# Will this change to a Trainium2 kernel pass its check?

The kernel runs 3 model parts in a row (whispe, codegen350, persimmon) on the 8 cores of one Trainium2 chip. It is written with Tile and Bass and kept as a source tree under src/, which a build step joins into one file. The check builds it, runs it in the instruction-level simulator with the race detector on, and compares the outputs with a reference. The source before the change passes.

## The change

~~~diff
--- a/src/common/finish.py
+++ b/src/common/finish.py
@@ -19,11 +19,12 @@
 def copy_rows(k, out, pair, rows):
     k.nc.vector.tensor_copy(out=out[rows, :WIDE], in_=pair[0][rows, 0, :])
     k.nc.scalar.copy(out=out[rows, WIDE:], in_=pair[1][rows, 0, :])
-def store(k, box, out, first, tiles, after=None):
+def store(k, box, out, first, tiles, after=None, last=False):
     view = out.rearrange("(j r t) c -> j t r c", r=8, t=SLICE)
     for i in range(tiles):
         rows = box[:, i * SLICE : (i + 1) * SLICE, :].rearrange("r t c -> t r c")
-        dma = k.nc.sync.dma_start(out=view[first + i], in_=rows, max_dma_last_dim=ROW)
+        queue = (k.nc.sync, k.nc.scalar)[i % 2 if last else 0]
+        dma = queue.dma_start(out=view[first + i], in_=rows, max_dma_last_dim=ROW)
         if after is not None:
             behind(k, dma, after, "keeps the queues free for an exchange")
 
--- a/src/common/norms.py
+++ b/src/common/norms.py
@@ -32,14 +32,20 @@
         self.mv = k.small.tile([PARTS, 1, 2], F32, name="ln_mv")
         moments_dve(k, self.halves, self.mv[rows, 0, :], rows)
         self.rstd = inverse_deviation(k, self.mv, rows)
-    def write(self, z):
+    def write(self, z, shared=True):
         k, rows, mean, rstd = self.k, self.rows, self.mv[self.rows, 0, 0:1], self.rstd[self.rows, :]
-        shift = k.small.tile([PARTS, 1], F32, name="ln_shift")
-        k.nc.vector.scalar_tensor_tensor(out=shift[rows, :], in0=mean, scalar=-1.0, in1=rstd, op0=ALU.mult, op1=ALU.mult)
-        k.nc.vector.tensor_scalar(
-            out=z[rows, :CHUNK], in0=self.halves[0], scalar1=mean, scalar2=rstd, op0=ALU.subtract, op1=ALU.mult
-        )
-        k.nc.scalar.activation(out=z[rows, CHUNK:], in_=self.halves[1], func=ACT.Identity, bias=shift[rows, :], scale=rstd)
+        if shared:
+            shift = k.small.tile([PARTS, 1], F32, name="ln_shift")
+            k.nc.vector.scalar_tensor_tensor(out=shift[rows, :], in0=mean, scalar=-1.0, in1=rstd, op0=ALU.mult, op1=ALU.mult)
+        for n in range(1 if shared else 2):
+            at = slice(CHUNK * n, CHUNK * (n + 1))
+            k.nc.vector.tensor_scalar(
+                out=z[rows, at], in0=self.halves[n], scalar1=mean, scalar2=rstd, op0=ALU.subtract, op1=ALU.mult
+            )
+        if shared:
+            k.nc.scalar.activation(
+                out=z[rows, CHUNK:], in_=self.halves[1], func=ACT.Identity, bias=shift[rows, :], scale=rstd
+            )
 def gain_bias(k, out, turned, gain, bias, engine):
     if engine == "act":
         k.nc.scalar.activation(out=out, in_=turned, func=ACT.Identity, bias=bias, scale=gain)
--- a/src/persimmon/finish.py
+++ b/src/persimmon/finish.py
@@ -11,5 +11,5 @@
     reduce_rows(k, pair, parts, ROWS, "p.bdn", (k["c.y"],), cols.start)
     copy_rows(k, y[:, cols], pair, ROWS)
     collect(k, k[f"e.p{half}"], y[ROWS, cols])
-    store(k, k[f"e.p{half}"], k.outs[2][:, cols], 0, TILES)
+    store(k, k[f"e.p{half}"], k.outs[2][:, cols], 0, TILES, last=half == 1)
 
--- a/src/persimmon/norm_in.py
+++ b/src/persimmon/norm_in.py
@@ -13,6 +13,7 @@
 def norm(k):
     RowNorm(k, k[f"c.total{ROWS.start}"], ROWS).write(k.take("p.z"))
 def send(k, bank):
-    own, to = k.take("p.zl"), hidden(k, "e.h1", 32)
-    turn_rows(k, "p_turn", bank, own, k["p.z"], ROWS, lambda half: k.exchange.gather_blocks(to, own[:], half))
+    own, to, flat = k.take("p.zl"), hidden(k, "e.h1", 32), "p r b c -> p r (b c)"
+    turn_rows(k, "p_turn", bank, own, k["p.z"], ROWS)
+    k.exchange.gather(to.rearrange(flat), own[:].rearrange("p b c -> p (b c)"))
 
--- a/src/schedule.py
+++ b/src/schedule.py
@@ -67,6 +67,7 @@
     p_norm.widen(k)
     w_out.prepare(k)
     fold = p_fold.Fold(k, 6)
+    warm(k, 5, 12)
     fold.step(4)
     w_out.project(k, w.LEAD, 2)
     fold.step(10)
@@ -76,10 +77,13 @@
     w_out.project(k, w.TRAIL, 0)
     fold.step(10)
     w_out.measure(k, w.TRAIL)
-    w_up.start(k, w.LEAD, "e.h0", 2, 2).run()
+    lead = w_up.start(k, w.LEAD, "e.h0", 2, 2)
+    lead.step(16)
+    lead.store()
+    w_out.send(k, w.TRAIL, 0, "e.h1", "w.hl1", shared=False)
+    lead.run()
+    w_out.keep(k, w.TRAIL)
     k.take("p.scaled")
-    w_out.send(k, w.TRAIL, 2, "e.h1", "w.hl1")
-    w_out.keep(k, w.TRAIL)
     k.stream.run_behind(p_plan.DOWN_LOADS[:2], k["w.arrived0"])
     w_down.run(k, LEAD, (0, 2, 4, 0))
     for j in LEAD:
--- a/src/whispe/out_proj.py
+++ b/src/whispe/out_proj.py
@@ -23,8 +23,8 @@
             nc.tensor.matmul(out, lhsT=mixg[:, r, :], rhs=wo[:, r, cols], start=False, stop=r == 7)
 def measure(k, rows):
     k.live[f"w.norm{rows.start}"] = RowNorm(k, k[f"w.sum{rows.start}"], rows)
-def send(k, rows, bank, landing, hl):
-    k[f"w.norm{rows.start}"].write(k["w.z"])
+def send(k, rows, bank, landing, hl, shared=True):
+    k[f"w.norm{rows.start}"].write(k["w.z"], shared)
     own, to = k.take(hl), hidden(k, landing, rows.stop - rows.start)
     turn_rows(k, "w_turn2", bank, own, k["w.z"], rows, lambda half: k.exchange.gather_blocks(to, own[:], half))
 def keep(k, rows):
~~~

## Review

The diff moves the whispe send for the trailing rows between lead.step(16) and lead.run() in src/schedule.py, changes its bank argument from 2 to 0, and adds warm(k, 5, 12). What stands around these calls in src/schedule.py, and which banks do the neighbours take?

~~~text
$ cat -n src/schedule.py | sed -n '30,109p'
30	    "c.attend", "c.up", "c.down", "w.last", "c.hand", "p.norm", "c.late", "p.up", "p.down", "p.finish", "end",
31	)
32	LEAD, TRAIL = range(4), range(4, 6)
33	C_LEAD, C_TRAIL = range(2, 4), range(2)
34	def shards():
35	    return {**w_plan.SHARDS, **c_plan.SHARDS, **p_plan.SHARDS}
36	def buffers(tables):
37	    weights = [*w_plan.WEIGHTS, *c_plan.WEIGHTS, *p_plan.WEIGHTS]
38	    return [*tables, *landing.BUFFERS, *weights, *w_plan.WORK, *c_plan.WORK, *p_plan.WORK]
39	def load(k):
40	    group = []
41	    w_norm.load(k)
42	    for one in (w_qkv.load, w_out.load, w_hand.load, c_norm.load, c_hand.load, p_finish.load):
43	        one(k, group)
44	    k.nc.scalar.preload_act_table_set(EXP_SET)
45	    k.stream.run(w_plan.LOADS[:3])
46	    k.stream.small(k.nc.sync, group)
47	    k.stream.run(w_plan.LOADS[3:] + c_plan.LOADS)
48	    for one in (w_up.load, c_up.load, p_up.load):
49	        one(k)
50	    w_attend.prepare(k)
51	    k.take_rows("w.xl", w.MINE)
52	    k.consts.late()
53	def fold_weights(k, blocks):
54	    for fb in blocks:
55	        p_fold.weights(k, fb)
56	def nothing():
57	    pass
58	def run(k):
59	    w_norm.run(k, w_qkv.Projections(k).step)
60	    k.stream.run(p_plan.UP_LOADS)
61	    k.local_rows(k["w.xl"], k.ins["whispe_x"], w.TILES)
62	    c_rotary.load(k)
63	    p_norm.load(k)
64	    w_attend.run(k)
65	    k.consts.selectors()
66	    c_rotary.tables(k)
67	    p_norm.widen(k)
68	    w_out.prepare(k)
69	    fold = p_fold.Fold(k, 6)
70	    fold.step(4)
71	    w_out.project(k, w.LEAD, 2)
72	    fold.step(10)
73	    w_out.measure(k, w.LEAD)
74	    w_out.send(k, w.LEAD, 4, "e.h0", "w.hl0")
75	    w_out.keep(k, w.LEAD)
76	    w_out.project(k, w.TRAIL, 0)
77	    fold.step(10)
78	    w_out.measure(k, w.TRAIL)
79	    w_up.start(k, w.LEAD, "e.h0", 2, 2).run()
80	    k.take("p.scaled")
81	    w_out.send(k, w.TRAIL, 2, "e.h1", "w.hl1")
82	    w_out.keep(k, w.TRAIL)
83	    k.stream.run_behind(p_plan.DOWN_LOADS[:2], k["w.arrived0"])
84	    w_down.run(k, LEAD, (0, 2, 4, 0))
85	    for j in LEAD:
86	        w_down.send(k, j)
87	    trail = w_up.start(k, w.TRAIL, "e.h1", 2, 4)
88	    trail.step(32)
89	    fold_weights(k, range(2, 6))
90	    trail.store()
91	    k.nc.scalar.preload_act_table_set(EXP_SET)
92	    k.take_rows("w.y", w.MINE)
93	    w_hand.total(k, w.LEAD, LEAD, 0)
94	    c_norm.norm(k)
95	    w_down.run(k, TRAIL, (2, 4))
96	    c_norm.send(k, 2)
97	    fold_weights(k, (6, 7, 0))
98	    w_hand.store(k, w.LEAD)
99	    c_attend.prepare(k)
100	    k.take_rows("c.y", c.MINE.stop)
101	    fold.step(8)
102	    fold.turn(5)
103	    warm(k, 5, 2)
104	    c_qkv.project(k, 3)
105	    k.stream.run_behind(p_plan.DOWN_LOADS[2:], k["c.arrived"])
106	    for j in TRAIL:
107	        w_down.send(k, j, k["c.arrived"])
108	    w_hand.to_rank0(k, w.LEAD)
109	    w_hand.to_output(k, w.LEAD, LEAD)
~~~

Lines 76 to 82 of src/schedule.py show project(TRAIL, 0) before the moved send, and w_up.start(LEAD, "e.h0", 2, 2) naming 2. Since the send now names bank 0, the same as project, what do project, send and keep in src/whispe/out_proj.py read and write there?

~~~text
$ cat -n src/whispe/out_proj.py | sed -n '1,45p'
1	from src.common.landing import hidden, mixed
2	from src.common.norms import RowNorm
3	from src.common.params import add_row, columns, row
4	from src.common.transpose import BLOCKS, turn_rows
5	from src.common.types import ALU
6	from src.whispe.config import MINE
7	def load(k, group):
8	    row(k, "w.bo", k.ins["whispe_b_o"], group)
9	    columns(k, "w.gm", k.ins["whispe_g_m"], BLOCKS, group)
10	    columns(k, "w.bm", k.ins["whispe_b_m"], BLOCKS, group)
11	def prepare(k):
12	    k.take("w.z")
13	    for name in ("w.hi", "w.lo"):
14	        k.take_rows(name, MINE)
15	def project(k, rows, bank):
16	    nc, wo, mixg = k.nc, k["w.wo"], mixed(k, rows.start, rows.stop)
17	    k.live[f"w.sum{rows.start}"] = pair = k.banks.pair("w_out", bank)
18	    for half, ps in enumerate(pair):
19	        cols, out = slice(512 * half, 512 * (half + 1)), ps[rows, 0, :]
20	        add_row(k, out, "w.bo", cols, start=True, stop=False)
21	        nc.tensor.matmul(out, lhsT=k.consts.ident[:, rows], rhs=k["w.xl"][:, cols], start=False, stop=False)
22	        for r in range(8):
23	            nc.tensor.matmul(out, lhsT=mixg[:, r, :], rhs=wo[:, r, cols], start=False, stop=r == 7)
24	def measure(k, rows):
25	    k.live[f"w.norm{rows.start}"] = RowNorm(k, k[f"w.sum{rows.start}"], rows)
26	def send(k, rows, bank, landing, hl):
27	    k[f"w.norm{rows.start}"].write(k["w.z"])
28	    own, to = k.take(hl), hidden(k, landing, rows.stop - rows.start)
29	    turn_rows(k, "w_turn2", bank, own, k["w.z"], rows, lambda half: k.exchange.gather_blocks(to, own[:], half))
30	def keep(k, rows):
31	    for half, ps in enumerate(k[f"w.sum{rows.start}"]):
32	        cols, x = slice(512 * half, 512 * (half + 1)), ps[rows, 0, :]
33	        k.nc.scalar.copy(out=k["w.hi"][rows, cols], in_=x)
34	        k.nc.vector.tensor_tensor(out=k["w.lo"][rows, cols], in0=x, in1=k["w.hi"][rows, cols], op=ALU.subtract)
~~~

The out_proj lines show that project takes the w.sum pair of w.TRAIL from banks.pair at bank 0, and keep reads that pair in lines 31 to 34, after send has given bank 0 to turn_rows. How do banks.pair and the other bank helpers in src/common place a tile?

~~~text
$ grep -rnE 'def |class |banks\.|\.release|\.tile\(' src/common/banks.py
4:class Banks:
5:    def __init__(self, pool):
7:    def f32(self, name, bank, count=1, parts=PARTS):
9:        return self.pool.tile([parts, count, WIDE], F32, offset=bank * BANK, name=name)
10:    def pair(self, name, bank):
12:    def bf16(self, name, bank, shape):
13:        return self.pool.tile(list(shape), BF16, offset=bank * BANK, name=name)
~~~

The out_proj lines show send handing its bank number to turn_rows, imported from src/common/transpose.py. Which bank tiles does turn_rows take, how many, and what does it write in them?

~~~text
$ cat -n src/common/transpose.py | sed -n '1,50p'
1	BLOCKS = 8
2	def turn(k, out, z, rows, block):
3	    src = z[rows, :].rearrange("t (p k) -> t k p", k=BLOCKS)[:, block, :]
4	    k.nc.tensor.matmul(out, lhsT=src, rhs=k.consts.ident[rows, rows], start=True, stop=True)
5	def turn_rows(k, name, bank, out, z, rows, send=None):
6	    n = rows.stop - rows.start
7	    for half in range(2):
8	        ps = k.banks.f32(name, bank + half)
9	        for i in range(BLOCKS // 2):
10	            turn(k, ps[:, 0, n * i : n * (i + 1)], z, rows, BLOCKS // 2 * half + i)
11	        at = slice(BLOCKS // 2 * half, BLOCKS // 2 * (half + 1))
12	        k.nc.vector.tensor_copy(out=out[:, at, :], in_=ps[:, 0, : n * BLOCKS // 2].rearrange("p (b t) -> p b t", t=n))
13	        if send:
14	            send(half)
15	def warm(k, bank, count):
16	    ps = k.banks.f32("warm", bank)
17	    for _ in range(count):
18	        k.nc.tensor.matmul(ps[:, 0, :], lhsT=k.consts.ones[:, :128], rhs=k.consts.ones[:], start=True, stop=True)
~~~

Lines 7 to 10 of src/common/transpose.py show turn_rows taking f32 banks 0 and 1 under bank 0, and line 4 a matmul that starts a new value in each, with offset placement in src/common/banks.py. Hazard: keep reads the w.sum pair of w.TRAIL from those banks afterwards. Which kind of pool holds the banks, and which places take them?

~~~text
$ grep -rnE 'tile_pool|Banks\(|banks\.|Pool\(|manual|def free|release|TileContext|priority' src
src/main.py:27:        k = Kit(tc, tc.nc, ins, outs, Arena(sbuf, schedule.buffers(TABLES), schedule.STAGES), Banks(psum), small)
src/main.py:29:        with open_exchange(tc, landing.allocate(k), landing.SENDS) as handle, tc.manual_schedule(engines=ORDERED):
src/common/transpose.py:8:        ps = k.banks.f32(name, bank + half)
src/common/transpose.py:16:    ps = k.banks.f32("warm", bank)
src/common/order.py:4:    k.tc.add_manual_dep(later.ins, earlier.ins.name, sync, reason=why)
src/common/attention.py:23:        ps = k.banks.f32(f"{self.tag}_s", self._next("s"), self.wide)
src/common/attention.py:35:        ps = k.banks.f32(f"{self.tag}_row", self.banks["row"])
src/common/attention.py:44:        ps = k.banks.f32(f"{self.tag}_st", self._next("st"))
src/common/attention.py:63:        ps = k.banks.f32(f"{self.tag}_av", self.banks["av"])
src/common/ffn.py:17:            ps = [k.banks.f32(f"{self.name}{i}", self.bank + first // per + i) for i in range(group // per)]
src/common/pipeline.py:15:                pair = pairs_at.get(bank) or k.banks.pair(name, bank)
src/whispe/norm_in.py:28:    ps = k.banks.f32("w_turn", 4 + fb % 4)
src/whispe/hand_over.py:8:    k.live[f"w.total{rows.start}"] = pair = k.banks.pair("w_sum", bank)
src/whispe/out_proj.py:17:    k.live[f"w.sum{rows.start}"] = pair = k.banks.pair("w_out", bank)
src/whispe/qkv.py:15:                self.ps[x] = k.banks.f32(f"w_{x}", half + 2 * i)
src/whispe/qkv.py:30:    ps = k.banks.f32("w_v", bank)
src/persimmon/ffn_up.py:12:        ps = [k.banks.f32("p_up", first // 2 + i) for i in range(2)]
src/persimmon/fold.py:7:        self.k, self.row = k, k.banks.pair("p_row", bank)
src/persimmon/fold.py:26:        ps = k.banks.f32("p_column", bank)
src/persimmon/finish.py:9:    cols, pair = slice(1024 * half, 1024 * (half + 1)), k.banks.pair("p_sum", 4 + 2 * half)
src/codegen350/hand_over.py:8:    k.live[f"c.total{rows.start}"] = pair = k.banks.pair("c_sum", bank)
src/codegen350/rotary.py:16:        ps = k.banks.bf16("c_angle", 6 + i, [PARTS, TILES, PARTS])
src/codegen350/rotary.py:22:    ps = k.banks.f32("c_swap", bank)
src/codegen350/qkv.py:9:    ps = [k.banks.f32(f"c_{x}", bank + i) for i, x in enumerate("qkv")]
src/codegen350/qkv.py:27:    nc, vt, v = k.nc, k.banks.bf16("c_vt", bank, [PARTS, TILES, PARTS]), k["c.v"]
~~~

Lines 9 and 13 of src/common/banks.py place a tile at offset bank * BANK. What does lib/concourse do when a pool tile with an offset overlaps an older tile that still has readers to come: wait, release, or refuse?

~~~text
$ grep -rnE 'offset.*(overlap|release|tile)|(overlap|release).*(offset|tile)|[Dd]eadlock' lib/concourse
(library or docs, not printed)
~~~

Lines 27 to 29 of src/main.py show Banks(psum) and a manual schedule over ORDERED engines, and no release line appears in src. The lib list pointed to tile_scheduler.py 119 to 146, where slot waits are added to a deadlock exception. When does a slot free an older tile, according to docs?

~~~text
$ grep -rnE 'slot|releas|offset=|stale|implicit' docs
(library or docs, not printed)
~~~

The grep in src pointed to src/main.py 27 to 29 for the PSUM pool and the manual schedule. How is the psum pool opened, and which engines are in ORDERED, so that program order binds keep behind the copy of turn_rows?

~~~text
$ cat -n src/main.py | sed -n '1,45p'
1	from concourse import mybir
2	from src import schedule
3	from src.common import landing
4	from src.common.arena import Arena, Buffer
5	from src.common.banks import Banks
6	from src.common.consts import Consts
7	from src.common.exchange import Exchange, open_exchange
8	from src.common.kit import Kit
9	from src.common.params import ROWS_SHAPE
10	from src.common.pipeline import Pipeline
11	from src.common.stream import Stream
12	from src.common.types import BF16
13	ORDERED = {mybir.EngineType.PE, mybir.EngineType.Activation, mybir.EngineType.DVE, mybir.EngineType.Pool}
14	TABLES = [
15	    Buffer("k.ident", (128, 128), BF16, "start", "end"),
16	    Buffer("k.select", (128, 6, 96), BF16, "start", "end"),
17	    Buffer("k.swap", (128, 128), BF16, "start", "end"),
18	    Buffer("k.mask_q", (128, 128), BF16, "start", "end"),
19	    Buffer("k.mask_k", (128, 128), BF16, "start", "end"),
20	    Buffer("k.ones", (128, 512), BF16, "start", "end"),
21	    Buffer("k.rows", ROWS_SHAPE, BF16, "start", "end"),
22	]
23	def input_shard_spec():
24	    return schedule.shards()
25	def tile_stack_whispe_codegen350_persimmon_kernel(tc, ins, outs):
26	    with tc.sbuf_pool(name="arena", bufs=1) as sbuf, tc.sbuf_pool(name="small", bufs=2) as small, tc.psum_pool(name="banks", bufs=1) as psum:
27	        k = Kit(tc, tc.nc, ins, outs, Arena(sbuf, schedule.buffers(TABLES), schedule.STAGES), Banks(psum), small)
28	        k.stream, k.pipeline = Stream(k), Pipeline(k)
29	        with open_exchange(tc, landing.allocate(k), landing.SENDS) as handle, tc.manual_schedule(engines=ORDERED):
30	            k.exchange = Exchange(k, handle)
31	            k.consts = Consts(k)
32	            schedule.load(k)
33	            schedule.run(k)
~~~

The earlier src grep showed src/common/ffn.py line 17 placing up-projection tiles by bank and group. Second hazard: which banks does w_up with LEAD hold at step 16, and does lead.store followed by lead.run write anything twice?

~~~text
$ cat -n src/common/ffn.py | sed -n '1,60p'
1	from src.common.types import ALU, PARTS, SLICE
2	def scale_block(k, h, kb, gain, bias):
3	    at = h[:, :, kb, :]
4	    return k.nc.vector.tensor_scalar(
5	        out=at, in0=at, scalar1=gain[:, kb : kb + 1], scalar2=bias[:, kb : kb + 1], op0=ALU.mult, op1=ALU.add
6	    )
7	class Up:
8	    def __init__(self, k, name, h, w, hid, bank, group, emit, before=None):
9	        self.k, self.name, self.h, self.w, self.hid = k, name, h, w, hid
10	        self.bank, self.group, self.emit, self.before = bank, group, emit, before
11	        self.ready, self.products = [], self._products()
12	    def _products(self):
13	        k, h, n, group = self.k, self.h, 8 * self.h.shape[3], self.group
14	        per = 512 // n
15	        blocks = h.shape[2]
16	        for first in range(0, self.hid.shape[1], group):
17	            ps = [k.banks.f32(f"{self.name}{i}", self.bank + first // per + i) for i in range(group // per)]
18	            at = [ps[i // per][:, 0, n * (i % per) : n * (i % per + 1)] for i in range(group)]
19	            for kb in range(blocks):
20	                if self.before and first == 0:
21	                    self.before(kb)
22	                for i, m in enumerate(range(first, first + group)):
23	                    k.nc.tensor.matmul(
24	                        at[i], lhsT=self.w[:, kb, PARTS * m : PARTS * (m + 1)], rhs=h[:, :, kb, :],
25	                        start=kb == 0 and i % per == 0, stop=kb == blocks - 1, skip_group_check=per > 1,
26	                    )
27	                    if kb == blocks - 1 and i % per == per - 1:
28	                        self.ready += [(m - d, at[i - d]) for d in reversed(range(per))]
29	                    yield
30	    def step(self, count):
31	        for _ in range(count):
32	            next(self.products, None)
33	    def store(self):
34	        split = "p (s j t) -> p s j t"
35	        while self.ready:
36	            m, pre = self.ready.pop(0)
37	            self.emit(m, self.hid[:, m, :].rearrange("p (j s t) -> p s j t", s=8, t=SLICE), pre.rearrange(split, s=8, t=SLICE))
38	    def run(self):
39	        for _ in self.products:
40	            self.store()
41	        self.store()
~~~

The src/main.py lines put PE, Activation, DVE and Pool under a manual schedule in program order; the ffn lines put up tiles from bank 2 upward, so w_up with base 2 does not lie in bank 0. docs/SKILL.md line 167 names the guide on offsets. What does it say, and where is the rule?

~~~text
$ cat -n docs/SKILL.md | sed -n '165,169p'
(library or docs, not printed)
~~~

The first src grep showed offset placement only; the rule for an older tile with readers still to come was not shown. What do the library sources say of a tile taken at an offset over an older one, and of an access to that older tile afterwards?

~~~text
$ grep -rnE 'offset=N|at an offset|placed tile|earlier tile|older tile|overlapping tile|tile'"'"'s bytes|released tile|after.{0,20}release|overwritten tile' lib/concourse
(library or docs, not printed)
~~~

The index line in docs/SKILL.md points to a section on tile offsets in programming-models/02-tile.md. What does the section say of a newer tile over one still read, in manual order?

~~~text
$ grep -rnE 'offset=|offset tile|[Tt]ile offsets|same bytes|overlap.*tile|tile.*overlap|last use|Deadlock detected' docs/programming-models/02-tile.md
grep: docs/programming-models/02-tile.md: No such file or directory
~~~

The tile section of the docs was not found under docs/programming-models, so the exact release rule was not shown. After the change, keep reads the w.sum pair of w.TRAIL in banks 0 and 1 after turn_rows takes both. Does the build find a cycle between the new bank tiles and the readers of the old pair?

## Verdict

1. The change sends the TRAIL rows of whispe in the middle of w_up for LEAD and gives turn_rows bank 0 in place of bank 2. keep(TRAIL) still comes after it.
2. src/schedule.py line 76 gives project(TRAIL) bank 0. src/whispe/out_proj.py line 17 stores that pair under w.sum with the start of its rows, and lines 31 to 34 of keep read it on the scalar and vector engines.
3. src/common/transpose.py lines 7 to 10 take f32 tiles at bank and bank + 1 and write them with matmuls. src/common/banks.py line 9 places them at bank * BANK. Before, these were banks 2 and 3; now they are the two banks of that w.sum pair, with keep still to come.
4. src/main.py lines 13 and 29 hold PE, Activation, DVE and Pool to program order. The turn matmul likely waits until the w.sum pair is released, after its last reader in keep. The DVE subtract of keep stands behind the DVE copy at transpose.py line 12, and that copy waits for the turn matmul. That closes a cycle. The release rule was not read; if the old tile were freed early, the result would be a bad read.
5. The up tiles of w_up with LEAD start at bank 2 (src/common/ffn.py line 17), so they do not lie in bank 0. step(16) followed by store and run takes each ready entry once, since store pops it.
6. Still open: the scalar queue for the last store, the single gather of p.zl, the warm tile in bank 5, and the later p.scaled. They weigh less than step 4.

Forecast: deadlock.

## The check

~~~text
tile_stack_whispe_codegen350_persimmon.py: 43 modules, 1329 lines
E   concourse.bass_interp.DeadlockException: Deadlock detected!
E   Tile p_wdn0_997 (needed by I-998, InstDMACopy from src/common/stream.py:16) is waiting for a slot of tag 'offset=33408 bytes=8192 bufs=1 align_bytes=32' of pool 'arena' (bufs=1); live tiles on the bytes of that tag's free slots: w_z_795.
E   Tile w_turn2_956 (needed by I-957, InstMatmult from src/common/transpose.py:4) is waiting for a slot of tag 'offset=0 bytes=2048 bufs=1 align_bytes=32' of pool 'banks' (bufs=1); all of that tag's slots are held by w_out0_884.
E   If the tiles on a line above must be live at the same time, raise bufs= for their tag or give some of them another tag.
E   If tiles on the same bytes must be live at the same time, give one of them other bytes, for example with offset= or a larger ring window.
Core 0 deadlocked waiting for tile slot p_wdn0_997 (space=SB, bytes=1048576, tag=Some("offset=33408 bytes=8192 bufs=1 align_bytes=32_arena_95")) in I-998
Core 0 deadlocked waiting for tile slot w_turn2_956 (space=PSUM, bytes=262144, tag=Some("offset=0 bytes=2048 bufs=1 align_bytes=32_banks_101")) in I-957
(cores stuck: [0]; every core's waits and its program are in check.log)
1 failed
~~~

## Finding the cause

The message answers that w_turn2_956 at PSUM offset 0 waits for w_out0_884, so PSUM bank 0 is part of the cycle. A place in the up banks is one choice for the patch. Which group size and banks does the whispe up projection use?

~~~text
$ grep -rnE 'LEAD|TRAIL|SLICE =|w\.hid|w\.hl1|w\.z"|Up\(|w\.up|p\.wdn|p\.scaled' src
src/schedule.py:29:    "start", "w.norm", "w.qkv", "w.attend", "w.out", "w.up", "w.down", "w.hand", "c.norm", "w.late", "c.qkv", 
src/schedule.py:32:LEAD, TRAIL = range(4), range(4, 6)
src/schedule.py:33:C_LEAD, C_TRAIL = range(2, 4), range(2)
src/schedule.py:72:    w_out.project(k, w.LEAD, 2)
src/schedule.py:74:    w_out.measure(k, w.LEAD)
src/schedule.py:75:    w_out.send(k, w.LEAD, 4, "e.h0", "w.hl0")
src/schedule.py:76:    w_out.keep(k, w.LEAD)
src/schedule.py:77:    w_out.project(k, w.TRAIL, 0)
src/schedule.py:79:    w_out.measure(k, w.TRAIL)
src/schedule.py:80:    lead = w_up.start(k, w.LEAD, "e.h0", 2, 2)
src/schedule.py:83:    w_out.send(k, w.TRAIL, 0, "e.h1", "w.hl1", shared=False)
src/schedule.py:85:    w_out.keep(k, w.TRAIL)
src/schedule.py:86:    k.take("p.scaled")
src/schedule.py:88:    w_down.run(k, LEAD, (0, 2, 4, 0))
src/schedule.py:89:    for j in LEAD:
src/schedule.py:91:    trail = w_up.start(k, w.TRAIL, "e.h1", 2, 4)
src/schedule.py:97:    w_hand.total(k, w.LEAD, LEAD, 0)
src/schedule.py:99:    w_down.run(k, TRAIL, (2, 4))
src/schedule.py:102:    w_hand.store(k, w.LEAD)
src/schedule.py:110:    for j in TRAIL:
src/schedule.py:112:    w_hand.to_rank0(k, w.LEAD)
src/schedule.py:113:    w_hand.to_output(k, w.LEAD, LEAD)
src/schedule.py:114:    lead, trail = c_up.start(k, c.LEAD, 0), c_up.start(k, c.TRAIL, 2)
src/schedule.py:131:    w_hand.total(k, w.TRAIL, TRAIL, 0)
src/schedule.py:132:    w_hand.store(k, w.TRAIL)
src/schedule.py:135:    w_hand.to_rank0(k, w.TRAIL)
src/schedule.py:136:    c_hand.total(k, c.LEAD, C_LEAD, 0)
src/schedule.py:140:    c_hand.store(k, c.LEAD)
src/schedule.py:141:    c_hand.to_rank0(k, c.LEAD)
src/schedule.py:143:    c_hand.total(k, c.TRAIL, C_TRAIL, 6)
src/schedule.py:144:    c_hand.store(k, c.TRAIL)
src/schedule.py:145:    c_hand.to_rank0(k, c.TRAIL)
src/schedule.py:146:    w_hand.to_output(k, w.TRAIL, TRAIL, k["p.arrived"])
src/schedule.py:147:    c_hand.to_output(k, c.LEAD, C_LEAD, k["p.arrived"])
src/schedule.py:148:    c_hand.to_output(k, c.TRAIL, C_TRAIL)
src/common/types.py:10:SLICE = 16
src/whispe/ffn_down.py:3:    pairs = [(k["w.hid"][:, m, :], k["w.wdn"][:, m, :]) for m in range(4)]
src/whispe/ffn_down.py:4:    k.pipeline.run("w_down", [k["w.hid"], k["w.wdn"]], [(bank, pairs, j, k.take(f"w.part{j}")) for bank, j in zip(banks, tiles)])
src/whispe/ffn_up.py:9:    if "w.hid" not in k.live:
src/whispe/ffn_up.py:10:        k.take("w.hid")
(62 lines in all)
~~~

The error output names p_wdn0 as a second waiter, held by w_z_795. Does the lead of check.log show which instructions the vector and tensor engines had reached, and which each waited for?

~~~text
$ cat -n check.log | sed -n '1,60p'
1	INFO:   [tile-sched] seeded slot tags at schedule_block entry: 118
2	Core 0, ins I-958, InstMatmult from src/common/transpose.py:4 deadlocked waiting for instruction I-957, InstMatmult from src/common/transpose.py:4 to start in instruction I-958
3	Core 0, ins I-959, InstMatmult from src/common/transpose.py:4 deadlocked waiting for instruction I-957, InstMatmult from src/common/transpose.py:4 to start in instruction I-959
4	Core 0, ins I-959, InstMatmult from src/common/transpose.py:4 deadlocked waiting for instruction I-958, InstMatmult from src/common/transpose.py:4 to start in instruction I-959
5	Core 0, ins I-960, InstMatmult from src/common/transpose.py:4 deadlocked waiting for instruction I-958, InstMatmult from src/common/transpose.py:4 to start in instruction I-960
6	Core 0, ins I-960, InstMatmult from src/common/transpose.py:4 deadlocked waiting for instruction I-957, InstMatmult from src/common/transpose.py:4 to start in instruction I-960
7	Core 0, ins I-960, InstMatmult from src/common/transpose.py:4 deadlocked waiting for instruction I-959, InstMatmult from src/common/transpose.py:4 to start in instruction I-960
8	Core 0, ins I-961, InstTensorCopy from src/common/transpose.py:12 deadlocked waiting for instruction I-958, InstMatmult from src/common/transpose.py:4 to complete in instruction I-961
9	Core 0, ins I-961, InstTensorCopy from src/common/transpose.py:12 deadlocked waiting for instruction I-960, InstMatmult from src/common/transpose.py:4 to complete in instruction I-961
10	Core 0, ins I-961, InstTensorCopy from src/common/transpose.py:12 deadlocked waiting for instruction I-957, InstMatmult from src/common/transpose.py:4 to complete in instruction I-961
11	Core 0, ins I-961, InstTensorCopy from src/common/transpose.py:12 deadlocked waiting for instruction I-959, InstMatmult from src/common/transpose.py:4 to complete in instruction I-961
12	Core 0, ins I-962, InstRemoteDMABroadcastHostgenTriggerAnt from src/common/exchange.py:8 deadlocked waiting for instruction I-961, InstTensorCopy from src/common/transpose.py:12 to complete in instruction I-962
13	Core 0, ins I-963, InstRemoteWaitInc from src/common/exchange.py:11 deadlocked waiting for instruction I-962, InstRemoteDMABroadcastHostgenTriggerAnt from src/common/exchange.py:8 to complete in instruction I-963
14	Core 0, ins I-965, InstMatmult from src/common/transpose.py:4 deadlocked waiting for instruction I-960, InstMatmult from src/common/transpose.py:4 to start in instruction I-965
15	Core 0, ins I-966, InstMatmult from src/common/transpose.py:4 deadlocked waiting for instruction I-965, InstMatmult from src/common/transpose.py:4 to start in instruction I-966
16	Core 0, ins I-967, InstMatmult from src/common/transpose.py:4 deadlocked waiting for instruction I-966, InstMatmult from src/common/transpose.py:4 to start in instruction I-967
[cut]
~~~

The diff calls w_up.start with bank 2 and group 2, and ffn.py line 17 divides by per. How does the whispe up projection in src/whispe build its Up object, its hidden tensor and its emit, which must read the banks before another tile takes them?

~~~text
$ cat -n src/whispe/ffn_up.py | sed -n '1,50p'
1	from src.common.ffn import Up, scale_block
2	from src.common.landing import hidden
3	from src.common.params import tall_columns
4	from src.common.types import ACT
5	from src.whispe.config import HIDDEN
6	def load(k):
7	    tall_columns(k, "w.bup", k.ins["whispe_b_up"], HIDDEN // 128)
8	def start(k, rows, landing, bank, group):
9	    if "w.hid" not in k.live:
10	        k.take("w.hid")
11	    h = hidden(k, landing, rows.stop - rows.start)
12	    def emit(m, out, pre):
13	        k.nc.scalar.activation(out=out, in_=pre, func=ACT.Gelu_apprx_tanh, bias=k["w.bup"][:, m : m + 1])
14	    def before(kb):
15	        k.live[f"w.arrived{rows.start}"] = scale_block(k, h, kb, k["w.gm"], k["w.bm"])
16	    positions = k["w.hid"][:, :, 8 * rows.start : 8 * rows.stop]
17	    return Up(k, "w_up", h, k["w.wup"], positions, bank, group, emit, before)
~~~

src/whispe/ffn_up.py shows the emit: line 13 is a scalar activation that reads the bank. check.log line 10 shows the copy I-961 of turn_rows waiting for I-957. The patch puts the turn in banks 4 and 5. Does the build then order every instruction, and do the outputs agree with the reference?

The message names w_turn2_956 at PSUM offset 0, held by w_out0_884. src/schedule.py line 77 projects TRAIL into banks 0 and 1, and keep at line 85 reads that pair. The change moved send to line 83 and gave it bank 0, so turn_rows takes the same banks first. Matmul I-957 waits for the release of w_out0, which needs the scalar copy and the vector subtract of keep. That subtract stands behind the vector copy I-961, which waits for I-957 (check.log line 10). The wait of p_wdn0_997 for w_z_795 likely follows from it, as the turn matmuls read w.z. Banks 2 and 3 belong to the first up group, and banks 4 and 5 are taken by the second group after the send.

~~~diff
--- a/src/schedule.py
+++ b/src/schedule.py
@@ -80,7 +80,7 @@
     lead = w_up.start(k, w.LEAD, "e.h0", 2, 2)
     lead.step(16)
     lead.store()
-    w_out.send(k, w.TRAIL, 0, "e.h1", "w.hl1", shared=False)
+    w_out.send(k, w.TRAIL, 4, "e.h1", "w.hl1", shared=False)
     lead.run()
     w_out.keep(k, w.TRAIL)
     k.take("p.scaled")
~~~

The build likely finds an order: the turn takes banks 4 and 5 after the warm tile, the second up group follows the copies, and keep still reads banks 0 and 1. The check likely passes, though the scalar store queue and the single gather of p.zl were not examined.

~~~text
tile_stack_whispe_codegen350_persimmon.py: 43 modules, 1329 lines
Relative error of output 0 in the simulator: 3.462e-03
Relative error of output 1 in the simulator: 4.902e-03
Relative error of output 2 in the simulator: 5.745e-03
1 passed
~~~

## Why

The changed src/schedule.py calls w_out.send for w.TRAIL with bank 0, so turn_rows in src/common/transpose.py takes banks 0 and 1. project had put the w.sum pair of w.TRAIL there, and keep, called later, still reads it. Tile's scheduler stopped the build: w_turn2_956 at PSUM offset 0 waited for a slot held by w_out0_884. The vector copy I-961 in turn_rows waited for matmul I-957, which needed that slot, while keep's vector subtract came later in the manual order. With bank 4 in that one call and the rest of the change kept, the check passed, which isolates the bank number.

In these runs, the send of w.TRAIL failed when its turn took the banks of the sum pair that keep had yet to read, and held with banks 2 and 3 before the change and 4 and 5 in the version that passed.

Read before the verdict: src/schedule.py:30-109, src/whispe/out_proj.py:1-45, src/common/transpose.py:1-50, src/main.py:1-45, src/common/ffn.py:1-60, docs/SKILL.md:165-169.
